# Will this change to a Trainium2 kernel pass its check?

The kernel runs 3 model parts in a row (swinl, fnetl, tinyllama) on the 8 cores of one Trainium2 chip. It is written with Tile and Bass and kept as a source tree under src/, which a build step joins into one file. The check builds it, runs it in the instruction-level simulator with the race detector on, and compares the outputs with a reference. The source before the change passes.

## The change

~~~diff
--- a/src/common/arena.py
+++ b/src/common/arena.py
@@ -8,7 +8,7 @@
     "w_mlp2": 16384,
     "w_l3": 69632,
     "out": 9216,
-    "x2": 23392,
+    "x2": 27488,
 }
 class Arena:
     def __init__(self, nc):
--- a/src/schedule.py
+++ b/src/schedule.py
@@ -94,6 +94,7 @@
     ln_mid.transposed(k)
     ln_mid.send(k, "c")
     ln_mid.to_channels(k)
+    k.rank_act = nc.scalar.partition_id()
     warm(k, 14, 7, hot(k, "w_v"))
     ln_mid.send(k, "d", k.at["h2cg"])
     k.stream.pieces(2, k.at["h2cg"], k.at["x1_1"], *(k.at[f"mix_got{m}_sent"] for m in range(3)))
@@ -145,36 +146,37 @@
     warm(k, 2, 7, hot(k))
     tokens.add(k, "red2_2", 2, 6)
     tokens.second(k, (2,), (6,), (lambda: warm(k, 2, 7, hot(k)), lambda: mlp.critical_rows(k, 2)))
+    k.pool.wait(*(k.at[f"partd{i}"] for i in range(3)))
     tokens.send_transposed(k, "z", t["y1o"][:, 2, :], 2, k.at["y1o2"], 7, k.dve)
     k.stream.until("w_dn3_3", k.at["z_sent"])
-    for i in range(3):
-        mlp.send(k, "d", i)
     ln_mid.send(k, "e")
     inputs.squares(k)
     fnetl_mlp.up(k, 0, 2, (2, 3))
     inputs.transposed(k)
     inputs.scale(k, 6)
+    for i in range(3):
+        mlp.reduce(k, i, k.at["z"])
 def last_part(k):
     down.second_half(k)
     tokens.send_rows(k, 2)
-    k.rank, k.rank_act = k.nc.sync.partition_id(), k.nc.scalar.partition_id()
+    k.rank = k.nc.sync.partition_id()
 def tinyllama(k):
     gate_up.matmuls(k, range(4))
     fnetl_mlp.down(k, 0, 0, 6, (k.act, k.act))
     fnetl_mlp.send(k, 0)
-    mlp.finish(k, "d", 2, ((32, 64), (64, 80)), k.at["y0c0"], k.at["y0c1"])
-    mlp.send_rows(k, k.at["y0c1"], k.at["y0d1"])
     down.pad(k)
     gate_up.matmuls(k, range(4, 8))
     fnetl_mlp.down(k, 1, 0, 6, (k.act, k.act))
     fnetl_mlp.send(k, 1)
+    mlp.finish_d(k, k.at["y0c0"], k.at["y0c1"])
+    mlp.send_rows(k, k.at["y0c1"], k.at["y0d"])
     mlp.up(k, "e", (2, 3, 6))
     gate_up.matmuls(k, range(8, 12))
     gate_up.matmuls(k, range(12, 16), (0,))
     gate_up.silu(k, 0)
     for i in range(2):
         mlp.down(k, "e", i, (2, 6)[i], (k.dve, k.act))
-        mlp.send(k, "e", i)
+        mlp.send(k, i)
     gate_up.matmuls(k, range(12, 16), (1,))
     gate_up.silu(k, 1)
     gate_up.transpose(k, 0, 1)
@@ -185,9 +187,9 @@
     for a in range(2):
         tokens.add(k, f"red2_{a}", a, 2 + a)
     tokens.second(k, (0, 1), (2, 3), (lambda: last_part(k), lambda: down.sums(k)))
-    mlp.finish(k, "e", 0, ((0, 32),))
+    mlp.finish_e(k, 0)
     for a in range(2):
         tokens.send_rows(k, a)
-    mlp.send_last_rows(k, k.at["y0e1"])
+    mlp.send_last_rows(k, k.at["y0e_rows"])
     down.finish(k)
 
--- a/src/swinl/ln_mid.py
+++ b/src/swinl/ln_mid.py
@@ -55,6 +55,9 @@
         k.act.wait(k.pe.mark(nc.tensor.matmul(out, lhsT=t["ones"][:], rhs=t["b_dn1"][:, 384 * n : 384 * n + 384], start=False, stop=True, skip_group_check=True)))
         dst = t["x1c"][64:128, :].rearrange("p (s j b) -> p j s b", s=8, b=16)[:, 3 * n : 3 * n + 3]
         k.at[f"x1c{n}"] = copy(k, k.act, dst, out[64:128, :].rearrange("p (j s b) -> p j s b", s=8, b=16))
-        k.give([k.at[f"x1c{n}"]], n)
     k.exchange.send("x1o", t["x1o"][:], t["x1c"][80:128, :], k.at["x1c0"], k.at["x1c1"], rearrange="R (a b) (S c) -> S (R b) a c", sizes={"a": 3, "S": 8})
+    for n in range(2):
+        k.act.wait(k.at["xn2_0"], k.at["xn2_1"])
+        k.at["x1b"] = copy(k, k.act, t["x1"][:, 384 * n : 384 * n + 384], k.arena.bank(n)[:, :384])
+        k.give([k.at["x1b"]], n)
 
--- a/src/swinl/mlp.py
+++ b/src/swinl/mlp.py
@@ -58,25 +58,29 @@
         if j % 2:
             dst, src = (t[name][:, j - 1 : j + 1, :].rearrange("p k r -> p (k r)") for name in ("redc", "partc"))
             k.exchange.send(f"redc{j // 2}", dst, src, done[-2:], rearrange="R (S b) f -> S (R b) f")
-def send(k, batch, i, *after):
-    dst, src = (k.t[name + batch][:, i, :] for name in ("red", "part"))
-    k.exchange.send(f"red{batch}{i}", dst, src, k.at[f"part{batch}{i}"], *after, rearrange="R (S b) f -> S (R b) f")
-def finish(k, batch, b0, rows, *after):
+def reduce(k, i, *after):
+    g = BATCHES["d"][0] + i
+    k.exchange.send(f"redd{i}", k.t["reds"][16 * g : 16 * g + 16, :], k.t["partd"][:, i, :], *after, reduce="R (S b) f -> S b f", op=OP.add)
+    k.sent.append(k.at[f"redd{i}"])
+def finish_d(k, *after):
+    k.dve.wait(k.at["x1b"], *(k.at[f"redd{i}_sent"] for i in range(3)), *after)
+    for rows in (slice(32, 64), slice(64, 80)):
+        k.at["y0d"] = k.dve.mark(k.nc.vector.tensor_tensor(out=k.t["y0"][rows, :], in0=k.t["reds"][rows, :], in1=k.t["x1"][rows, :], op=OP.add))
+def send(k, i):
+    dst, src = (k.t[name][:, i, :] for name in ("rede", "parte"))
+    k.exchange.send(f"rede{i}", dst, src, k.at[f"parte{i}"], rearrange="R (S b) f -> S (R b) f")
+def finish_e(k, b0):
     nc, t = k.nc, k.t
-    lo, hi = BATCHES[batch]
     k.take(b0, b0 + 1)
     for n in range(2):
         c, out = slice(384 * n, 384 * n + 384), k.arena.bank(b0 + n)[:, :384]
-        nc.tensor.matmul(out, lhsT=t["ones"][:], rhs=t["b_dn1"][:, c], start=True, stop=False)
-        for g in range(lo, hi):
-            k.pe.wait(k.at[f"red{batch}{g - lo}"])
+        for g in range(2):
+            k.pe.wait(k.at[f"rede{g}"])
             at = 128 - 16 * g
-            inst = nc.tensor.matmul(out, lhsT=t["wsel"][:, at : at + 128], rhs=t["red" + batch][:, g - lo, c], start=False, stop=g == hi - 1)
-        k.dve.wait(k.pe.mark(inst), k.at["x1s1"], *after)
-        for r0, r1 in rows:
-            done = k.dve.mark(nc.vector.tensor_tensor(out=t["y0"][r0:r1, c], in0=out[r0:r1, :], in1=t["x1"][r0:r1, c], op=OP.add))
-        k.give([done], b0 + n)
-        k.at[f"y0{batch}{n}"] = done
+            inst = nc.tensor.matmul(out, lhsT=t["wsel"][:, at : at + 128], rhs=t["rede"][:, g, c], start=g == 0, stop=g == 1)
+        k.dve.wait(k.pe.mark(inst), k.at["x1b"])
+        k.at["y0e_rows"] = k.dve.mark(nc.vector.tensor_tensor(out=t["y0"][:32, c], in0=out[:32, :], in1=t["x1"][:32, c], op=OP.add))
+        k.give([k.at["y0e_rows"]], b0 + n)
 def critical_rows(k, b0):
     nc, t = k.nc, k.t
     k.take(b0, b0 + 1)
--- a/src/swinl/plan.py
+++ b/src/swinl/plan.py
@@ -46,7 +46,7 @@
     ("h2dg", "w_in", 0, [128, 8, 6, 48], BF16),
     ("hidd", "w_in", 4608, [128, 3, 3, 128], BF16),
     ("partd", "w_in", 6912, [128, 3, 768], BF16),
-    ("redd", "w_in", 11520, [128, 3, 768], BF16),
+    ("reds", "w_in", 11520, [128, 768], BF16),
     ("rede", "w_in", 16128, [128, 2, 768], BF16),
     ("h2eg", "w_in", 0, [128, 8, 6, 32], BF16),
     ("hide", "x2", 21856, [128, 3, 2, 128], BF16),
--- a/src/tinyllama/down.py
+++ b/src/tinyllama/down.py
@@ -20,7 +20,7 @@
     for n in range(4):
         m = k.pe.mark(part(k, n, range(3, HID_TILES)))
         lane, c = (k.dve, k.act)[n % 2], slice(512 * n, 512 * n + 512)
-        lane.wait(m, *(k.at[f"redd{i}_sent"] for i in range(3)))
+        lane.wait(m)
         bank = k.arena.bank(BANKS[n])
         done = copy(k, lane, t["part3"][:, c], bank)
         k.give([done], BANKS[n])
--- a/src/tinyllama/plan.py
+++ b/src/tinyllama/plan.py
@@ -13,7 +13,7 @@
     ("th", "w_dft", 4096, [128, 704], F32),
     ("hid3", "w_dft", 6912, [128, 704], BF16),
     ("hidT3", "w_in", 4608, [128, 6, 128], BF16),
-    ("part3", "w_in", 6912, [128, 2048], BF16),
+    ("part3", "x2", 23392, [128, 2048], BF16),
     ("y2", "w_in", 21248, [128, 512], BF16),
     ("gated", "w_dft", 8704, [128, 704], F32),
     ("red3", "x2", 17760, [96, 2048], BF16),
~~~

## Review

The change moves part3 to x2, grows x2, replaces redd by reds with a reducing exchange, and moves partition_id on the scalar engine. First question: what does src/schedule.py run after line 140, up to the end, around the removed and added exchanges?

~~~text
$ cat -n src/schedule.py | sed -n '140,200p'
140	        tokens.low_part(k, a)
141	    k.stream.pieces(2, k.at["red2_2"])
142	    tokens.begin_second(k, 2, 6)
143	    for i in range(3):
144	        mlp.down(k, "d", i, (0, 4)[i % 2], (k.act, k.act))
145	    warm(k, 2, 7, hot(k))
146	    tokens.add(k, "red2_2", 2, 6)
147	    tokens.second(k, (2,), (6,), (lambda: warm(k, 2, 7, hot(k)), lambda: mlp.critical_rows(k, 2)))
148	    tokens.send_transposed(k, "z", t["y1o"][:, 2, :], 2, k.at["y1o2"], 7, k.dve)
149	    k.stream.until("w_dn3_3", k.at["z_sent"])
150	    for i in range(3):
151	        mlp.send(k, "d", i)
152	    ln_mid.send(k, "e")
153	    inputs.squares(k)
154	    fnetl_mlp.up(k, 0, 2, (2, 3))
155	    inputs.transposed(k)
156	    inputs.scale(k, 6)
157	def last_part(k):
158	    down.second_half(k)
159	    tokens.send_rows(k, 2)
160	    k.rank, k.rank_act = k.nc.sync.partition_id(), k.nc.scalar.partition_id()
161	def tinyllama(k):
162	    gate_up.matmuls(k, range(4))
163	    fnetl_mlp.down(k, 0, 0, 6, (k.act, k.act))
164	    fnetl_mlp.send(k, 0)
165	    mlp.finish(k, "d", 2, ((32, 64), (64, 80)), k.at["y0c0"], k.at["y0c1"])
166	    mlp.send_rows(k, k.at["y0c1"], k.at["y0d1"])
167	    down.pad(k)
168	    gate_up.matmuls(k, range(4, 8))
169	    fnetl_mlp.down(k, 1, 0, 6, (k.act, k.act))
170	    fnetl_mlp.send(k, 1)
171	    mlp.up(k, "e", (2, 3, 6))
172	    gate_up.matmuls(k, range(8, 12))
173	    gate_up.matmuls(k, range(12, 16), (0,))
174	    gate_up.silu(k, 0)
175	    for i in range(2):
176	        mlp.down(k, "e", i, (2, 6)[i], (k.dve, k.act))
177	        mlp.send(k, "e", i)
178	    gate_up.matmuls(k, range(12, 16), (1,))
179	    gate_up.silu(k, 1)
180	    gate_up.transpose(k, 0, 1)
181	    for a in range(2):
182	        tokens.begin_second(k, a, 2 + a)
183	    down.first_half(k)
184	    gate_up.transpose(k, 1, 4)
185	    for a in range(2):
186	        tokens.add(k, f"red2_{a}", a, 2 + a)
187	    tokens.second(k, (0, 1), (2, 3), (lambda: last_part(k), lambda: down.sums(k)))
188	    mlp.finish(k, "e", 0, ((0, 32),))
189	    for a in range(2):
190	        tokens.send_rows(k, a)
191	    mlp.send_last_rows(k, k.at["y0e1"])
192	    down.finish(k)
~~~

The file layout of src/ is not yet known. Question: which files exist under src/, and which of them could define the exchange?

~~~text
$ wc -l src/*
    1 src/NAME
  206 src/build.py
   37 src/common/arena.py
   62 src/common/consts.py
   12 src/common/exchange.py
   26 src/common/gather.py
   41 src/common/kernel.py
   22 src/common/lanes.py
   19 src/common/norm.py
   47 src/common/stream.py
    3 src/common/types.py
    4 src/common/warm.py
    4 src/fnetl/config.py
   65 src/fnetl/fourier.py
   16 src/fnetl/loads.py
   39 src/fnetl/mlp.py
   30 src/fnetl/plan.py
   30 src/fnetl/tables.py
   82 src/fnetl/tokens.py
    6 src/main.py
  192 src/schedule.py
   23 src/shards.py
   18 src/stores.py
  147 src/swinl/attention.py
    9 src/swinl/config.py
   50 src/swinl/ln_in.py
   59 src/swinl/ln_mid.py
   38 src/swinl/loads.py
   26 src/swinl/mix.py
   98 src/swinl/mlp.py
   25 src/swinl/oproj.py
   56 src/swinl/plan.py
   49 src/swinl/qkv.py
    3 src/tinyllama/config.py
   47 src/tinyllama/down.py
   46 src/tinyllama/gate_up.py
   38 src/tinyllama/inputs.py
   14 src/tinyllama/loads.py
   21 src/tinyllama/plan.py
 1711 total
~~~

The schedule shows fnetl running the removed d exchanges at lines 150 to 151 and tinyllama the finish of d at line 165; the files are listed. Next question: how does src/common/exchange.py handle sends, and which engine and semaphores does it use?

~~~text
$ cat -n src/common/exchange.py | sed -n '1,12p'
1	class Exchange:
2	    def __init__(self, k):
3	        self.k, self.n = k, 0
4	    def send(self, name, dst, src, *after, **form):
5	        k, tc = self.k, self.k.tc
6	        got, sent = tc.alloc_semaphore(f"got_{self.n}", fresh=True), tc.alloc_semaphore(f"sent_{self.n}")
7	        self.n += 1
8	        k.pool.wait(*after)
9	        i = k.nc.gpsimd.remote_dma_broadcast_einops(dst, src, remote_sem=got, local_sem=sent, **form)
10	        k.at[name] = got, i.ins.remote_sem_inc()
11	        k.at[name + "_sent"] = sent, k.nc.gpsimd.remote_dma_broadcast_local_sem_inc
12	        k.sent.append(k.at[name + "_sent"])
~~~

The change edits a tile of this plan, redd, which becomes reds. Next question: which tiles of src/swinl/plan.py lie in w_in and x2, and at what offsets?

~~~text
$ cat -n src/swinl/plan.py | sed -n '1,56p'
1	from src.common.types import BF16, F32
2	DRAM = [("y0g", [768, 768], BF16)]
3	PLAN = [
4	    ("w_q", "w_in", 0, [128, 6, 384], BF16),
5	    ("w_k", "w_in", 4608, [128, 6, 384], BF16),
6	    ("w_v", "w_in", 9216, [128, 6, 384], BF16),
7	    ("vtab", "w_in", 13824, [128, 3, 480], BF16),
8	    ("w_o", "w_o", 0, [128, 6, 768], BF16),
9	    ("w_up1", "w_mlp1", 0, [128, 6, 384], BF16),
10	    ("w_dn1", "w_mlp1", 4608, [128, 3, 768], BF16),
11	    ("colb", "const", 1152, [128, 48], BF16),
12	    ("rows", "const", 1248, [6, 128], BF16),
13	    ("cols", "const", 1504, [128, 60], F32),
14	    ("b_o", "const", 1760, [1, 768], BF16),
15	    ("b_dn1", "const", 3296, [1, 768], BF16),
16	    ("st1", "const", 4832, [128, 2, 12], F32),
17	    ("mv1", "const", 4928, [128, 2, 4], F32),
18	    ("mx", "const", 4960, [128, 6, 4], F32),
19	    ("rs", "const", 5056, [128, 3, 8], F32),
20	    ("st2", "const", 5152, [128, 12], F32),
21	    ("mv2", "const", 5216, [128, 4], F32),
22	    ("xw", "w_in", 16704, [128, 2, 768], BF16),
23	    ("p", "w_in", 19776, [128, 2, 4, 256], BF16),
24	    ("xn", "w_l3", 0, [128, 2, 768], BF16),
25	    ("hT", "w_l3", 3072, [128, 6, 256], BF16),
26	    ("qT", "w_l3", 6144, [128, 3, 256], BF16),
27	    ("kT", "w_l3", 7680, [128, 3, 256], BF16),
28	    ("v", "w_l3", 9216, [128, 2, 12, 33], BF16),
29	    ("pT", "w_l3", 25088, [128, 4, 8, 128], BF16),
30	    ("mix", "w_l3", 14912, [128, 3, 2, 128], BF16),
31	    ("mix_got", "w_l3", 17984, [128, 3, 2, 128], BF16),
32	    ("mixT", "w_l3", 19520, [128, 2, 3, 4, 32], BF16),
33	    ("x_own", "w_l3", 33280, [128, 768], BF16),
34	    ("x_got", "w_l3", 21056, [128, 768], BF16),
35	    ("b_v", "w_l3", 24128, [1, 384], BF16),
36	    ("x1", "x2", 0, [128, 768], F32),
37	    ("xn2", "x2", 3072, [128, 768], BF16),
38	    ("y0", "x2", 4608, [128, 768], BF16),
39	    ("h2c", "x2", 6144, [128, 6, 48], BF16),
40	    ("h2d", "x2", 6720, [128, 6, 48], BF16),
41	    ("h2e", "x2", 7296, [128, 6, 32], BF16),
42	    ("h2cg", "w_l3", 45056, [128, 8, 6, 48], BF16),
43	    ("hidc", "w_l3", 49664, [128, 3, 3, 128], BF16),
44	    ("partc", "w_l3", 51968, [128, 6, 384], BF16),
45	    ("redc", "w_l3", 56576, [128, 6, 384], BF16),
46	    ("h2dg", "w_in", 0, [128, 8, 6, 48], BF16),
47	    ("hidd", "w_in", 4608, [128, 3, 3, 128], BF16),
48	    ("partd", "w_in", 6912, [128, 3, 768], BF16),
49	    ("redd", "w_in", 11520, [128, 3, 768], BF16),
50	    ("rede", "w_in", 16128, [128, 2, 768], BF16),
51	    ("h2eg", "w_in", 0, [128, 8, 6, 32], BF16),
52	    ("hide", "x2", 21856, [128, 3, 2, 128], BF16),
53	    ("parte", "w_dft", 27648, [128, 2, 768], BF16),
54	    ("x1c", "w_o", 0, [128, 768], BF16),
55	    ("y0ge", "out", 0, [128, 2, 768], BF16),
56	]
~~~

The change moves part3 here. Next question: which tiles of src/tinyllama/plan.py lie in x2 and w_in, and at what offsets?

~~~text
$ cat -n src/tinyllama/plan.py | sed -n '1,21p'
1	from src.common.types import BF16, F32
2	PLAN = [
3	    ("w_gate", "w_l3", 0, [128, 16, 704], BF16),
4	    ("w_up3", "w_l3", 22528, [128, 16, 704], BF16),
5	    ("w_dn3", "w_l3", 45056, [128, 6, 2048], BF16),
6	    ("g_rows", "const", 7168, [16, 128], BF16),
7	    ("g_col", "const", 7424, [128, 16], F32),
8	    ("ms", "const", 7488, [128, 8], F32),
9	    ("rms_own", "w_dft", 32320, [128, 2], F32),
10	    ("rms", "w_dft", 32352, [128, 2], F32),
11	    ("square", "w_dft", 32384, [128, 128], BF16),
12	    ("hT3", "w_dft", 0, [128, 16, 128], BF16),
13	    ("th", "w_dft", 4096, [128, 704], F32),
14	    ("hid3", "w_dft", 6912, [128, 704], BF16),
15	    ("hidT3", "w_in", 4608, [128, 6, 128], BF16),
16	    ("part3", "w_in", 6912, [128, 2048], BF16),
17	    ("y2", "w_in", 21248, [128, 512], BF16),
18	    ("gated", "w_dft", 8704, [128, 704], F32),
19	    ("red3", "x2", 17760, [96, 2048], BF16),
20	    *((f"y2g{n}", "x2", 7680 + 1024 * n, [128, 512], BF16) for n in range(4)),
21	]
~~~

The change replaces send and finish in this file. Next question: how do up, down, send and finish in src/swinl/mlp.py read and write the tiles and banks?

~~~text
$ cat -n src/swinl/mlp.py | sed -n '1,80p'
1	from src.common.gather import to_rank0
2	from src.common.lanes import copy
3	from src.common.types import ACT, OP
4	from src.swinl.config import BATCHES, HIDDEN_TILES
5	from src.swinl.ln_in import col
6	def up(k, batch, banks):
7	    nc, t = k.nc, k.t
8	    lo, hi = BATCHES[batch]
9	    blocks, arrivals = hi - lo, k.at[f"h2{batch}g"]
10	    w = t["w_up1"][:].rearrange("p k (c m) -> p k m c", m=HIDDEN_TILES)
11	    k.pe.wait(k.at["w_up1"])
12	    step = 6 // len(arrivals)
13	    outs, last = [], {}
14	    for i, arrived in enumerate(arrivals):
15	        for m in range(HIDDEN_TILES):
16	            if i == 0:
17	                k.take(banks[m])
18	                outs.append(k.arena.bank(banks[m])[:, : 128 * blocks])
19	            k.pe.wait(arrived)
20	            for kt in range(step * i, step * i + step):
21	                last[m] = nc.tensor.matmul(outs[m], lhsT=w[:, kt, m, :], rhs=t[f"h2{batch}g"][:, :, kt, :], start=kt == 0, stop=kt == 5)
22	            if i == len(arrivals) - 1:
23	                gelu(k, batch, m, outs[m], k.pe.mark(last[m]), banks[m])
24	def gelu(k, batch, m, out, ready, bank):
25	    blocks = BATCHES[batch][1] - BATCHES[batch][0]
26	    k.act.wait(ready)
27	    dst = k.t["hid" + batch][:, m].rearrange("p a (r b) -> p r a b", b=16)
28	    src = out.rearrange("p (r a b) -> p r a b", a=blocks, b=16)
29	    k.at[f"hid{batch}{m}"] = k.act.mark(k.nc.scalar.activation(dst, src, ACT.Gelu_apprx_tanh, bias=col(k, "b_up", m)))
30	    k.give([k.at[f"hid{batch}{m}"]], bank)
31	def down(k, batch, i, b0, lanes):
32	    nc, t = k.nc, k.t
33	    k.pe.wait(k.at["w_dn1"], *(k.at[f"hid{batch}{m}"] for m in range(HIDDEN_TILES)))
34	    k.take(b0, b0 + 1)
35	    done = []
36	    for n, lane in enumerate(lanes):
37	        out = k.arena.bank(b0 + n)[:, :384]
38	        for m in range(HIDDEN_TILES):
39	            inst = nc.tensor.matmul(out, lhsT=t["hid" + batch][:, m, i, :], rhs=t["w_dn1"][:, m, 384 * n : 384 * n + 384], start=m == 0, stop=m == 2)
40	        lane.wait(k.pe.mark(inst))
41	        done.append(copy(k, lane, t["part" + batch][:, i, 384 * n : 384 * n + 384], out))
42	        k.give([done[n]], b0 + n)
43	    k.at[f"part{batch}{i}"] = done
44	def down_channels(k, banks):
45	    nc, t = k.nc, k.t
46	    k.pe.wait(k.at["w_dn1"], *(k.at[f"hidc{m}"] for m in range(HIDDEN_TILES)))
47	    done = []
48	    for j in range(6):
49	        b = banks[j % len(banks)]
50	        k.take(b)
51	        out = k.arena.bank(b)[:, :384]
52	        for m in range(HIDDEN_TILES):
53	            inst = nc.tensor.matmul(out, lhsT=t["w_dn1"][:, m, 128 * j : 128 * j + 128], rhs=t["hidc"][:, m].rearrange("p a r -> p (a r)"), start=m == 0, stop=m == 2)
54	        lane = (k.dve, k.act)[j % 2]
55	        lane.wait(k.pe.mark(inst))
56	        done.append(copy(k, lane, t["partc"][:, j, :], out))
57	        k.give(done[-1:], b)
58	        if j % 2:
59	            dst, src = (t[name][:, j - 1 : j + 1, :].rearrange("p k r -> p (k r)") for name in ("redc", "partc"))
60	            k.exchange.send(f"redc{j // 2}", dst, src, done[-2:], rearrange="R (S b) f -> S (R b) f")
61	def send(k, batch, i, *after):
62	    dst, src = (k.t[name + batch][:, i, :] for name in ("red", "part"))
63	    k.exchange.send(f"red{batch}{i}", dst, src, k.at[f"part{batch}{i}"], *after, rearrange="R (S b) f -> S (R b) f")
64	def finish(k, batch, b0, rows, *after):
65	    nc, t = k.nc, k.t
66	    lo, hi = BATCHES[batch]
67	    k.take(b0, b0 + 1)
68	    for n in range(2):
69	        c, out = slice(384 * n, 384 * n + 384), k.arena.bank(b0 + n)[:, :384]
70	        nc.tensor.matmul(out, lhsT=t["ones"][:], rhs=t["b_dn1"][:, c], start=True, stop=False)
71	        for g in range(lo, hi):
72	            k.pe.wait(k.at[f"red{batch}{g - lo}"])
73	            at = 128 - 16 * g
74	            inst = nc.tensor.matmul(out, lhsT=t["wsel"][:, at : at + 128], rhs=t["red" + batch][:, g - lo, c], start=False, stop=g == hi - 1)
75	        k.dve.wait(k.pe.mark(inst), k.at["x1s1"], *after)
76	        for r0, r1 in rows:
77	            done = k.dve.mark(nc.vector.tensor_tensor(out=t["y0"][r0:r1, c], in0=out[r0:r1, :], in1=t["x1"][r0:r1, c], op=OP.add))
78	        k.give([done], b0 + n)
79	        k.at[f"y0{batch}{n}"] = done
80	def critical_rows(k, b0):
~~~

The change adds copies into x1 at the end of this file. Next question: which engine and bank held x1 and the bias sum in src/swinl/ln_mid.py before, and who waits for x1s1?

~~~text
$ cat -n src/swinl/ln_mid.py | sed -n '1,59p'
1	from src.common import norm
2	from src.common.lanes import copy
3	from src.common.types import ACT, BF16, OP
4	from src.swinl.config import BATCHES, EPS
5	from src.swinl.ln_in import col
6	def normalize(k):
7	    nc, t = k.nc, k.t
8	    for n in range(2):
9	        y = k.arena.bank(n)[:, :384]
10	        k.dve.wait(k.at[f"x1_{n}"])
11	        m = k.dve.mark(nc.vector.bn_stats(out=t["st2"][:, 6 * n : 6 * n + 6], in_=y))
12	        k.act.wait(m)
13	        k.at[f"x1s{n}"] = k.act.mark(nc.scalar.copy(t["x1"][:, 384 * n : 384 * n + 384], y))
14	        k.give([k.at[f"x1s{n}"]], n)
15	    ready = norm.finish(k, t["st2"][:], t["mv2"][:], EPS, m)
16	    m = norm.shift(k, t["mv2"][:], ready)
17	    k.act.wait(m, k.at["x1s1"])
18	    k.at["xn2_1"] = k.act.mark(nc.scalar.activation(t["xn2"][:, 384:], t["x1"][:, 384:], ACT.Identity, bias=t["mv2"][:, 2:3], scale=t["mv2"][:, 1:2]))
19	    k.dve.wait(k.at["x1s0"])
20	    k.at["xn2_0"] = k.dve.mark(nc.vector.tensor_scalar(out=t["xn2"][:, :384], in0=t["x1"][:, :384], scalar1=t["mv2"][:, 0:1], scalar2=t["mv2"][:, 1:2], op0=OP.subtract, op1=OP.mult))
21	def transposed(k):
22	    nc, t = k.nc, k.t
23	    banks = []
24	    xn = t["xn2"][:].rearrange("p (c k) -> p k c", k=6)
25	    k.pe.wait(k.at["xn2_0"], k.at["xn2_1"])
26	    for half in range(2):
27	        b = 2 + half
28	        k.take(b)
29	        pt = k.arena.bank(b, dtype=BF16).rearrange("p (k c) -> p k c", c=128)
30	        for j in range(3):
31	            kt = 3 * half + j
32	            inst = nc.tensor.transpose(pt[:, j, :], xn[:, kt, :], t["ident"][:])
33	        (k.dve, k.act)[half].wait(k.pe.mark(inst), k.at["cols"])
34	        banks.append(pt)
35	    for batch, (lo, hi) in BATCHES.items():
36	        for j in range(3):
37	            src, dst = [b[:, j, 16 * lo : 16 * hi] for b in banks], t["h2" + batch]
38	            a = k.dve.mark(nc.vector.tensor_scalar(out=dst[:, j, :], in0=src[0], scalar1=col(k, "g_m", j), scalar2=col(k, "b_m", j), op0=OP.mult, op1=OP.add))
39	            b = k.act.mark(nc.scalar.activation(dst[:, 3 + j, :], src[1], ACT.Identity, bias=col(k, "b_m", 3 + j), scale=col(k, "g_m", 3 + j)))
40	        k.at["h2" + batch] = [a, b]
41	    k.give([a], 2)
42	    k.give([b], 3)
43	def send(k, batch, *after):
44	    src, dst, marks = k.t["h2" + batch], k.t[f"h2{batch}g"], k.at["h2" + batch]
45	    parts = ((0, 3, marks[:1]), (3, 6, marks[1:])) if batch == "c" else ((0, 6, marks),)
46	    for i, (lo, hi, ready) in enumerate(parts):
47	        out = dst[:, :, lo:hi, :].rearrange("p r k c -> p r (k c)")
48	        k.exchange.send(f"h2{batch}g{i}", out, src[:, lo:hi, :].rearrange("p k c -> p (k c)"), ready, *after, repeat="R p c -> S p R c")
49	    k.at[f"h2{batch}g"] = [k.at[f"h2{batch}g{i}"] for i in range(len(parts))]
50	def to_channels(k):
51	    nc, t = k.nc, k.t
52	    for n in range(2):
53	        k.pe.wait(k.at[f"x1s{n}"], k.at["colb"])
54	        out = k.arena.bank(n)[:, :384]
55	        k.act.wait(k.pe.mark(nc.tensor.matmul(out, lhsT=t["ones"][:], rhs=t["b_dn1"][:, 384 * n : 384 * n + 384], start=False, stop=True, skip_group_check=True)))
56	        dst = t["x1c"][64:128, :].rearrange("p (s j b) -> p j s b", s=8, b=16)[:, 3 * n : 3 * n + 3]
57	        k.at[f"x1c{n}"] = copy(k, k.act, dst, out[64:128, :].rearrange("p (j s b) -> p j s b", s=8, b=16))
58	        k.give([k.at[f"x1c{n}"]], n)
59	    k.exchange.send("x1o", t["x1o"][:], t["x1c"][80:128, :], k.at["x1c0"], k.at["x1c1"], rearrange="R (a b) (S c) -> S (R b) a c", sizes={"a": 3, "S": 8})
~~~

Hazards after these lines: the reduce form, where finish_d waits for redd_sent; x1 overwritten with the bias while others may read it or add the bias again; part3 now at x2 23392, where hide ends at 21856 + 1536 = 23392; banks 0 and 1 held longer; partd and pool order. Question: what do critical_rows and the row sends read?

~~~text
$ cat -n src/swinl/mlp.py | sed -n '80,98p'
80	def critical_rows(k, b0):
81	    nc, t = k.nc, k.t
82	    k.take(b0, b0 + 1)
83	    k.pe.wait(k.at["xrow"], k.at["consts"])
84	    for n in range(2):
85	        out = k.arena.bank(b0 + n)[:, :384]
86	        for a in range(3):
87	            at = 128 - 16 * (5 + a)
88	            x = t["xrow"][:, a].rearrange("b r (j c) -> b j r c", c=16)[:, 3 * n : 3 * n + 3]
89	            inst = nc.tensor.matmul(out, lhsT=t["wsel"][:16, at : at + 128], rhs=x, start=a == 0, stop=a == 2)
90	        k.act.wait(k.pe.mark(inst))
91	        k.at[f"y0c{n}"] = copy(k, k.act, t["y0"][64:128, 384 * n : 384 * n + 384], out[64:128, :])
92	        k.give([k.at[f"y0c{n}"]], b0 + n)
93	def send_rows(k, *after):
94	    rows = k.dram["y0g"][:, :].rearrange("(g r b) c -> r g b c", r=8, b=16)
95	    own = [(rows[0][g - 2], k.t["y0"][16 * g : 16 * g + 16, :]) for g in range(2, 8)]
96	    to_rank0(k, "y0g", lambda r: [(rows[r], k.t["y0"][32:128, :])], own, *after)
97	def send_last_rows(k, *after):
98	    k.exchange.send("y0e", k.t["y0ge"][:], k.t["y0"][:32, :], *after, repeat="R (g b) c -> S (R b) g c", sizes={"g": 2})
~~~

Exchange line 9 passes the form on to remote_dma_broadcast_einops. The reducing form must be handled by the library as well. Next question: where in lib/concourse is remote_dma_broadcast_einops defined?

~~~text
$ grep -rnE 'remote_dma_broadcast_einops|sbuf_base|def remote_sem_inc|remote_dma_broadcast_local_sem_inc|def partition_id|def _remote_dma_reduce|remote_dma_reduce' lib/concourse
(library or docs, not printed)
~~~

The change takes the redd_sent wait out of src/tinyllama/down.py, which holds the part3 use. Next question: what orders the write of part3 and red3 against other tiles in x2?

~~~text
$ cat -n src/tinyllama/down.py | sed -n '1,47p'
1	from src.common.lanes import copy
2	from src.common.types import OP
3	from src.tinyllama.config import HID_TILES
4	BANKS = (6, 7, 0, 1)
5	SUM = 4
6	def part(k, n, tiles):
7	    nc, t = k.nc, k.t
8	    for m in tiles:
9	        w = 64 if m == HID_TILES - 1 else 128
10	        inst = nc.tensor.matmul(k.arena.bank(BANKS[n]), lhsT=t["hidT3"][:w, m, :], rhs=t["w_dn3"][:w, m, 512 * n : 512 * n + 512], start=m == 0, stop=m == HID_TILES - 1)
11	    return inst
12	def first_half(k):
13	    k.take(*BANKS)
14	    k.pe.wait(k.at["hidT3_0"], k.at["w_dn3_0"], k.at["w_dn3_1"])
15	    for n in range(4):
16	        part(k, n, range(3))
17	def second_half(k):
18	    t = k.t
19	    k.pe.wait(k.at["hidT3_1"], *(k.at[f"w_dn3_{i}"] for i in range(4)))
20	    for n in range(4):
21	        m = k.pe.mark(part(k, n, range(3, HID_TILES)))
22	        lane, c = (k.dve, k.act)[n % 2], slice(512 * n, 512 * n + 512)
23	        lane.wait(m, *(k.at[f"redd{i}_sent"] for i in range(3)))
24	        bank = k.arena.bank(BANKS[n])
25	        done = copy(k, lane, t["part3"][:, c], bank)
26	        k.give([done], BANKS[n])
27	        k.exchange.send(f"red3_{n}", t["red3"][:, c], t["part3"][32:, c], done, rearrange="R (S b) f -> S (R b) f")
28	def pad(k):
29	    for n in range(4):
30	        k.at["y2g_zero"] = k.pool.mark(k.nc.gpsimd.memset(k.t[f"y2g{n}"][:32, :], 0.0))
31	def sums(k):
32	    nc, t = k.nc, k.t
33	    k.take(SUM)
34	    y = k.arena.bank(SUM)
35	    for n in range(4):
36	        k.pe.wait(k.at[f"red3_{n}"])
37	        rows = slice(32 * n, 32 * n + 32)
38	        m = k.pe.mark(nc.tensor.matmul(y[rows, :], lhsT=t["wsel12"][:], rhs=t["red3"][:, 512 * n : 512 * n + 512], start=True, stop=True, skip_group_check=True))
39	        k.act.wait(m)
40	        done = copy(k, k.act, t["y2"][rows, :], y[rows, :])
41	        k.exchange.send(f"y2g_{n}", t[f"y2g{n}"][32:, :], t["y2"][32 * n : 32 * n + 12, :], done, repeat="R b f -> S (R b) f")
42	def finish(k):
43	    nc, t = k.nc, k.t
44	    for n in range(4):
45	        got, z = t[f"y2g{n}"][:], t["z_rows"][:, 512 * (n % 2) : 512 * (n % 2) + 512]
46	        k.dve.wait(k.at[f"y2g_{n}"], k.at["y2g_zero"], k.at["y1g2"])
47	        k.at[f"y2_{n}"] = k.dve.mark(nc.vector.tensor_tensor(out=got, in0=got, in1=z, op=OP.add))
~~~

src/schedule.py line 148 sends z. Next question: how do the sends in src/fnetl/tokens.py wait, and what stands on the pool engine between the partd wait and the z send?

~~~text
$ cat -n src/fnetl/tokens.py | sed -n '1,80p'
1	from src.common import norm
2	from src.common.lanes import copy
3	from src.common.types import BF16, OP
4	def window(k, h):
5	    return k.t["wsel"][:, 128 - 16 * h : 256 - 16 * h]
6	def eps(k, bank):
7	    k.nc.tensor.matmul(k.arena.bank(bank)[:, 128:130], lhsT=k.t["ones_f"][:], rhs=k.t["eps_row"][:, :2], start=False, stop=False, skip_group_check=True)
8	def begin_first(k, a, bank):
9	    nc, t = k.nc, k.t
10	    k.take(bank)
11	    k.pe.wait(k.at["xrow"], k.at["consts"], k.at["mean8"], k.at["eps_row"])
12	    x = t["xrow"][:, a].rearrange("b r (j c) -> b j r c", c=16)
13	    for h in range(8):
14	        nc.tensor.matmul(k.arena.bank(bank)[:, :128], lhsT=window(k, h)[:16], rhs=x[:, h], start=h == 0, stop=False, skip_group_check=True)
15	def begin_second(k, a, bank):
16	    nc, t = k.nc, k.t
17	    k.take(bank)
18	    k.pe.wait(k.at[f"x1hi{a}"], k.at[f"x1lo{a}"], k.at["rows2"])
19	    v = k.arena.bank(bank)[:, :128]
20	    nc.tensor.matmul(v, lhsT=t["blk8"][:], rhs=t["rows2"][:, 4, :], start=True, stop=False, skip_group_check=True)
21	    for name in ("x1hi", "x1lo"):
22	        nc.tensor.matmul(v, lhsT=t["ident"][:], rhs=t[name][:, a, :], start=False, stop=False, skip_group_check=True)
23	def add(k, name, a, bank):
24	    nc, t = k.nc, k.t
25	    eps(k, bank)
26	    k.pe.wait(k.at[name])
27	    for h in range(8):
28	        inst = nc.tensor.matmul(k.arena.bank(bank)[:, :128], lhsT=window(k, h), rhs=t["red2"][:, a, 128 * h : 128 * h + 128], start=False, stop=h == 7, skip_group_check=True)
29	    k.at[f"v_{name}"] = k.pe.mark(inst)
30	def normalize(k, tiles, meanwhile):
31	    nc, t = k.nc, k.t
32	    v = {a: k.arena.bank(bank) for _, a, bank, _, _ in tiles}
33	    mv = {a: t["mv3"][:, a, :] for a in v}
34	    ready, rstd, done = {}, {}, []
35	    for name, a, *_ in tiles:
36	        k.dve.wait(k.at[f"v_{name}"], k.at["gains"])
37	        k.dve.then(nc.vector.bn_stats(out=t["st3"][:, a, :], in_=v[a][:, :128]))
38	        k.dve.then(nc.vector.bn_aggr(out=mv[a][:, 0:2], in_=t["st3"][:, a, :]))
39	        ready[a] = k.dve.mark(nc.vector.scalar_tensor_tensor(out=mv[a][:, 1:2], in0=mv[a][:, 0:1], scalar=mv[a][:, 0:1], in1=mv[a][:, 1:2], op0=OP.mult, op1=OP.add))
40	    meanwhile[0]()
41	    for a in v:
42	        k.pe.wait(ready[a])
43	        ready[a] = k.pe.mark(nc.tensor.matmul(v[a][:, 128:130], lhsT=t["mean8"][:], rhs=mv[a][:, 0:2], start=False, stop=True, skip_group_check=True))
44	    meanwhile[1]()
45	    for a in v:
46	        k.dve.wait(ready[a])
47	        k.dve.then(nc.vector.tensor_copy(mv[a][:, 2:4], v[a][:, 128:130]))
48	        m = k.dve.mark(nc.vector.scalar_tensor_tensor(out=mv[a][:, 4:5], in0=mv[a][:, 2:3], scalar=mv[a][:, 2:3], in1=mv[a][:, 3:4], op0=OP.mult, op1=OP.subtract, reverse1=True))
49	        rstd[a] = norm.rsqrt(k, mv[a][:, 5:6], mv[a][:, 4:5], m)
50	    for _, a, bank, i, _ in tiles:
51	        m = k.dve.mark(nc.vector.scalar_tensor_tensor(out=t["t1"][:, a, :], in0=v[a][:, :128], scalar=mv[a][:, 2:3], in1=t["gains"][:, i, :], op0=OP.subtract, op1=OP.mult))
52	        k.give([m], bank)
53	    for _, a, _, i, out in tiles:
54	        k.dve.wait(m, rstd[a])
55	        done.append(k.dve.mark(nc.vector.scalar_tensor_tensor(out=out, in0=t["t1"][:, a, :], scalar=mv[a][:, 5:6], in1=t["gains"][:, i + 1, :], op0=OP.mult, op1=OP.add)))
56	    return done
57	def nothing():
58	    pass
59	def first(k, blocks, banks, meanwhile=(nothing, nothing)):
60	    done = normalize(k, [(f"yf{a}", a, bank, 0, k.t["x1hi"][:, a, :]) for a, bank in zip(blocks, banks)], meanwhile)
61	    k.at.update({f"x1hi{a}": m for a, m in zip(blocks, done)})
62	def second(k, blocks, banks, meanwhile=(nothing, nothing)):
63	    done = normalize(k, [(f"red2_{a}", a, bank, 2, k.t["y1o"][:, a, :]) for a, bank in zip(blocks, banks)], meanwhile)
64	    k.at.update({f"y1o{a}": m for a, m in zip(blocks, done)})
65	def low_part(k, a):
66	    nc, t = k.nc, k.t
67	    m = k.dve.mark(nc.vector.scalar_tensor_tensor(out=t["x1f"][:, a, :], in0=t["t1"][:, a, :], scalar=t["mv3"][:, a, 5:6], in1=t["gains"][:, 1, :], op0=OP.mult, op1=OP.add))
68	    k.dve.wait(m, k.at[f"x1hi{a}"])
69	    k.at[f"x1lo{a}"] = k.dve.mark(nc.vector.tensor_tensor(out=t["x1lo"][:, a, :], in0=t["x1f"][:, a, :], in1=t["x1hi"][:, a, :], op=OP.subtract))
70	def send_transposed(k, name, src, a, ready, bank, lane):
71	    nc, t = k.nc, k.t
72	    k.take(bank)
73	    k.pe.wait(ready)
74	    pt = k.arena.bank(bank, dtype=BF16)[:, :128]
75	    m = k.pe.mark(nc.tensor.transpose(pt, src, t["ident"][:]))
76	    lane.wait(m)
77	    done = copy(k, lane, t["xTo"][:, a, :], pt)
78	    k.give([done], bank)
79	    k.exchange.send(name, t["xT"][:, a], t["xTo"][:, a, :], done, repeat="R p f -> S p R f")
80	def send_rows(k, a, *after):
~~~

Next question: what does lib/concourse/tile.py say in lines 630 to 709 about the local semaphore of the reduce form?

~~~text
$ cat -n lib/concourse/tile.py | sed -n '630,709p'
(library or docs, not printed)
~~~

tile.py 648 to 651, on a collective block's sends with local_sem=, says that a reduce= broadcast reads the sources of the peers and writes the own output, and that the end of this write shows only on the local_sem= slot. The kernel makes the same broadcast directly on gpsimd, so redd_sent likely guards reds. The sum's rounding and the instruction cost of the early partition_id were not shown and stay open. Does the check on the changed kernel pass?

## Verdict

1. The change sums the d parts by a reducing DMA into reds, folds the bias into x1, and moves part3 and the row sends.
2. A reduce reads peer partd. Each Pool waits for its partd marks before sending z, and reduces after receiving z, so all sources are ready. Its local semaphore likely marks the landed sum, as tile.py 648 to 651 has it for a collective block's reduce= broadcast with local_sem=; finish_d waits for it.
3. down.py 23 guarded partd by redd_sent. part3 now occupies x2 23392 to 27488; hide ends at 21856 + 1536 = 23392 and red3 at 17760 + 4096 = 21856. reds starts at 11520, where partd ends at 6912 + 4608.
4. Banks 0 and 1 hold x1 plus bias after to_channels. The second copy follows xn2_0 and xn2_1 and precedes give. finish_d and finish_e wait for x1b and add no bias; critical_rows already carried it through x1c.
5. Waiting for z needs only work ahead of each core's z send, so no cycle appears. h2eg follows the red2_2 arrivals, through y1o2 and z.
6. Open: reduce encoding limits, bf16 rounding and the early partition_id; the weightiest, rounding and encoding, likely hold.

Forecast: passes.

## The check

~~~text
tile_stack_swinl_fnetl_tinyllama.py: 37 modules, 1552 lines
Relative error of output 0 in the simulator: 4.323e-03
Relative error of output 1 in the simulator: 5.455e-03
Relative error of output 2 in the simulator: 6.889e-03
1 passed
~~~

## What the pass rests on

The check passed, with relative errors of 4.3e-03 to 6.9e-03. The safety rests on the reduce not starting before every peer's partd is ready. Question: what do the steps of src/tinyllama/inputs.py between the z send and the reduces make Pool wait for?

~~~text
$ cat -n src/tinyllama/inputs.py | sed -n '1,38p'
1	from src.common import norm
2	from src.common.types import ACT, BF16, OP
3	from src.tinyllama.config import EPS
4	ORDER = tuple(range(16))
5	def gain(k, bank):
6	    nc, t = k.nc, k.t
7	    k.take(bank)
8	    k.pe.wait(k.at["g_rows"], k.at["ident"])
9	    pt = k.arena.bank(bank, dtype=BF16)[:, :16]
10	    k.dve.wait(k.pe.mark(nc.tensor.transpose(pt, t["g_rows"][:], t["ident"][:16, :16])))
11	    k.at["g_col"] = k.dve.mark(nc.vector.tensor_copy(t["g_col"][:], pt))
12	    k.give([k.at["g_col"]], bank)
13	def transposed(k):
14	    nc, t = k.nc, k.t
15	    k.dve.wait(k.at["z"], k.at["g_col"], k.at["yf_mm0_1"], k.at["yf_mm1_1"])
16	    for kt in ORDER:
17	        h = kt % 8
18	        src, g = t["xT"][:, 2, :, 16 * h : 16 * h + 16], t["g_col"][:, kt : kt + 1]
19	        dst = t["hT3"][:, kt, :].rearrange("p (r b) -> p r b", b=16)
20	        k.at[f"hT3_{kt}"] = k.dve.mark(nc.vector.tensor_scalar_mul(dst, src, g))
21	def squares(k):
22	    k.act.wait(k.at["y1o2"])
23	    k.at["squares"] = k.act.mark(k.nc.scalar.activation(k.t["square"][:], k.t["y1o"][:, 2, :], ACT.Square, accum_out=k.t["ms"][:, 0:1]))
24	def scale(k, bank):
25	    nc, t = k.nc, k.t
26	    ms, own = t["ms"], t["rms_own"]
27	    k.take(bank)
28	    k.pe.wait(k.at["squares"])
29	    out = k.arena.bank(bank)[:, :1]
30	    m = k.pe.mark(nc.tensor.matmul(out, lhsT=t["mean8"][:], rhs=ms[:, 0:1], start=True, stop=True))
31	    k.dve.wait(m)
32	    m = k.dve.mark(nc.vector.tensor_scalar(out=ms[:, 1:2], in0=out, scalar1=1.0 / 128, scalar2=EPS, op0=OP.mult, op1=OP.add))
33	    k.give([m], bank)
34	    r = norm.rsqrt(k, ms[:, 2:3], ms[:, 1:2], m)
35	    k.dve.wait(r)
36	    k.dve.then(nc.vector.tensor_scalar_mul(own[:, 0:1], ms[:, 2:3], 0.5))
37	    m = k.dve.mark(nc.vector.tensor_tensor(out=own[:, 1:2], in0=ms[:, 2:3], in1=own[:, 0:1], op=OP.mult))
38	    k.exchange.send("rms", t["rms"][:], own[:16, :], m, repeat="R b f -> S (R b) f")
~~~

The normalization before the z send may run on the engine that writes partd, which would hide a missing wait. Question: which lanes does src/common/norm.py use for its reciprocal square root, and does DVE wait on Act there?

~~~text
$ cat -n src/common/norm.py | sed -n '1,19p'
1	from src.common.types import OP
2	def stats(k, st, chunks, *after):
3	    k.dve.wait(*after)
4	    for i, x in enumerate(chunks):
5	        m = k.dve.mark(k.nc.vector.bn_stats(out=st[:, 6 * i : 6 * i + 6], in_=x))
6	    return m
7	def finish(k, st, mv, eps, m):
8	    nc = k.nc
9	    k.dve.wait(m)
10	    k.dve.then(nc.vector.bn_aggr(out=mv[:, 0:2], in_=st))
11	    m = k.dve.mark(nc.vector.tensor_scalar_add(mv[:, 1:2], mv[:, 1:2], eps))
12	    return rsqrt(k, mv[:, 1:2], mv[:, 1:2], m)
13	def rsqrt(k, out, x, *after):
14	    k.pool.wait(*after)
15	    n = x.shape[0]
16	    return k.pool.mark(k.nc.gpsimd.tensor_tensor(out=out, in0=x, in1=k.t["neg_half"][:n, 0:1], op=OP.pow))
17	def shift(k, mv, *after):
18	    k.dve.wait(*after)
19	    return k.dve.mark(k.nc.vector.scalar_tensor_tensor(out=mv[:, 2:3], in0=mv[:, 0:1], scalar=-1.0, in1=mv[:, 1:2], op0=OP.mult, op1=OP.mult))
~~~

Pool may also issue loads or waits for the stream between the z send and the reduces. Question: on which lane does src/common/stream.py wait, and could it order Pool after z arrivals?

~~~text
$ cat -n src/common/stream.py | sed -n '1,47p'
1	RING = 3
2	HEAD = 13
3	PIECE = 4096
4	class Stream:
5	    def __init__(self, k):
6	        self.k, self.n, self.queue, self.begun = k, 0, [], []
7	        self.ring = [k.tc.alloc_semaphore(f"load_{i}") for i in range(RING + HEAD)]
8	    def add(self, loads):
9	        for name, dst, src in loads:
10	            rows = dst.shape[1] if len(dst.shape) == 3 else 1
11	            step = rows
12	            while step > 1 and 2 * step * dst.shape[-1] > PIECE:
13	                step = -(-step // 2)
14	            for lo in range(0, rows, step):
15	                hi = min(lo + step, rows)
16	                part = (dst, src) if rows == 1 else (dst[:, lo:hi, :], src[:, lo:hi, :])
17	                self.queue.append((name if hi == rows else None, *part))
18	    def until(self, last, *after):
19	        self.k.sp.wait(*after)
20	        while self.issue() != last:
21	            pass
22	    def pieces(self, n, *after):
23	        self.k.sp.wait(*after)
24	        for _ in range(n):
25	            self.issue()
26	    def issue(self):
27	        k = self.k
28	        name, dst, src = self.queue.pop(0)
29	        i, turn = (RING + self.n, 0) if self.n < HEAD else ((self.n - HEAD) % RING, (self.n - HEAD) // RING)
30	        self.n += 1
31	        if turn:
32	            k.sp.wait((self.ring[i], 16 * turn))
33	        k.nc.sync.dma_start(out=dst, in_=src).then_inc(self.ring[i], 16)
34	        self.begun.append((self.ring[i], 16 * (turn + 1)))
35	        if name:
36	            k.at[name], self.begun = self.begun, []
37	        return name
38	class Side:
39	    def __init__(self, k, lane, name):
40	        self.k, self.lane, self.name, self.n = k, lane, name, 0
41	    def load(self, parts, *after):
42	        sem = self.k.tc.alloc_semaphore(f"{self.name}_{self.n}")
43	        self.n += 1
44	        self.lane.wait(*after)
45	        for dst, src in parts:
46	            self.lane.e.dma_start(out=dst, in_=src).then_inc(sem, 16)
47	        return sem, 16 * len(parts)
~~~

norm.py 14 to 16 runs rsqrt on Pool, after DVE waited for z, so Pool follows z even without its explicit wait; inputs.py makes PE follow Act through squares, which covers the own partd alone. The stream waits on the sync engine. Does removing the partd wait before the z send expose peers' reads?

The reduce of each core reads partd in all peers. Their readiness travels with z: Pool waits for the three partd marks before it sends z, and a core reduces after z arrived. Without this wait, z rests on the DVE copy of the transpose, which follows PE but not the last Act copies into partd tiles 1 and 2. Later steps order only a core's own Act copies before its Pool. A peer's remote read should then have no order with those Act writes, which the race detector should report.

~~~diff
--- a/src/schedule.py
+++ b/src/schedule.py
@@ -146,7 +146,6 @@
     warm(k, 2, 7, hot(k))
     tokens.add(k, "red2_2", 2, 6)
     tokens.second(k, (2,), (6,), (lambda: warm(k, 2, 7, hot(k)), lambda: mlp.critical_rows(k, 2)))
-    k.pool.wait(*(k.at[f"partd{i}"] for i in range(3)))
     tokens.send_transposed(k, "z", t["y1o"][:, 2, :], 2, k.at["y1o2"], 7, k.dve)
     k.stream.until("w_dn3_3", k.at["z_sent"])
     ln_mid.send(k, "e")
~~~

Likely a data race: RaceCondition from the race detector in the run, between the reduce's remote read of partd in a peer and that peer's Act copy into partd; the build likely succeeds.

~~~text
tile_stack_swinl_fnetl_tinyllama.py: 37 modules, 1551 lines
E   concourse.bass_interp.WorkerRaceCondition: Worker process crashed during simulation: 1 (exit code 1), 2 (exit code 1), 3 (exit code 1), 4 (exit code 1), 5 (exit code 1), 6 (exit code 1), 7 (exit code 1)
E   Worker 1 raised bass_rust.RaceCondition: Multi-core race on timed_kernel/partd_151: prior op issued by core 0, current op issued by core 6 (detected on core 0)
E   READ(timed_kernel/partd_151) without proper synchronization with prior op WRITE(timed_kernel/partd_151) which is core 0 Activation instruction #86, but this READ is only synchronized with core 0 Activation instructions through #85.
E   Prior Instruction I-1473 : ACT TensorCopy wait:S[pe_lane]>=91 out=[dt.bfloat16@timed_kernel/partd_151_set+768:[[2304, 128], [1, 384]]] in=[dt.float32@arena_psum_set+2048:[[4096, 128], [1, 384]]]  update:S[act_lane]++1 layer=timed_kernel
E   Current Instruction I-1641 :  PL RemoteDMABroadcastHostgenTriggerAnt out=[dt.bfloat16@timed_kernel/reds_152_set+36864:[[768, 16], [1, 768]]] in=[dt.bfloat16@timed_kernel/partd_151_set+768:[[2304, 128], [1, 768]]] contiguous_bytes=1536 remote_sem=177 remote_sem_name=got_23 local_sem_update=SyncUpdate(sync_type='semaphore', id=178, ant_name='sent_23', update_mode='sem-add-imm', update_value=16, update_reg=None) src_stride_d=4194304 src_stride_i=262144 src_stride_j=0 dst_stride_s=0 dst_stride_i=262144 dst_stride_j=0 dim_i=16 dim_j=1 dst_shared=False cce=1 cce_dtype=6 replica_group_size=8 port_peer_only=False  layer=timed_kernel
E   Prior WRITE AP: PhysicalAccessPattern(ap=[[2304, 128], [1, 384]], offset=768, dtype=dt.bfloat16, dynamic_ap_info=None, memref='timed_kernel/partd_151', memsetref='timed_kernel/partd_151_set', shape_register=None, bass_ap=None)
E   Current READ AP: PhysicalAccessPattern(ap=[[2304, 16], [1, 768]], offset=221952, dtype=dt.bfloat16, dynamic_ap_info=None, memref='timed_kernel/partd_151', memsetref='timed_kernel/partd_151_set', shape_register=None, bass_ap=None)
E   Shadow view of prior WRITE:1272
E   Shadow view of current READ:1344
E   Prior Instruction Traceback:
E     File "test_sim_stack_swinl_fnetl_tinyllama.py", line 1161, in test_tile_stack_swinl_fnetl_tinyllama
E       _rtest()
E     File "test_sim_stack_swinl_fnetl_tinyllama.py", line 867, in test_tile_stack_swinl_fnetl_tinyllama
E       _ret = tile_stack_swinl_fnetl_tinyllama_kernel(tc, ins, outs)
E     File "src/main.py:6, in tile_stack_swinl_fnetl_tinyllama_kernel
E       schedule__run(tc, ins, outs)
E     File "src/schedule.py:28, in schedule__run
E       schedule__fnetl(k)
E     File "src/schedule.py:145, in schedule__fnetl
E       swinl_mlp__down(k, "d", i, (0, 4)[i % 2], (k.act, k.act))
E     File "src/swinl/mlp.py:41, in swinl_mlp__down
E       done.append(common_lanes__copy(k, lane, t["part" + batch][:, i, 384 * n : 384 * n + 384], out))
E     File "src/common/lanes.py:22, in common_lanes__copy
E       return lane.mark(k.nc.scalar.copy(dst, src) if lane is k.act else k.nc.vector.tensor_copy(dst, src))
E   Current Instruction Traceback:
E     File "test_sim_stack_swinl_fnetl_tinyllama.py", line 1161, in test_tile_stack_swinl_fnetl_tinyllama
E       _rtest()
E     File "test_sim_stack_swinl_fnetl_tinyllama.py", line 867, in test_tile_stack_swinl_fnetl_tinyllama
E       _ret = tile_stack_swinl_fnetl_tinyllama_kernel(tc, ins, outs)
E     File "src/main.py:6, in tile_stack_swinl_fnetl_tinyllama_kernel
E       schedule__run(tc, ins, outs)
E     File "src/schedule.py:28, in schedule__run
E       schedule__fnetl(k)
E     File "src/schedule.py:157, in schedule__fnetl
E       swinl_mlp__reduce(k, i, k.at["z"])
E     File "src/swinl/mlp.py:63, in swinl_mlp__reduce
E       k.exchange.send(f"redd{i}", k.t["reds"][16 * g : 16 * g + 16, :], k.t["partd"][:, i, :], *after, reduce="R (S b) f -> S b f", op=common_types__OP.add)
E     File "src/common/exchange.py:9, in send
E       i = k.nc.gpsimd.remote_dma_broadcast_einops(dst, src, remote_sem=got, local_sem=sent, **form)
E     File "concourse/bass.py", line 830, in remote_dma_broadcast_einops
E   (The other workers' errors are in this exception's `raised`, and on stderr.)
1 failed
~~~

## Why

In the changed kernel, a core's reduce in src/swinl/mlp.py reads partd in its peers. In src/schedule.py Pool waits for its own three partd marks before it sends z, and the reduces are issued after z has arrived, so z carries the readiness of partd across cores. The run without that Pool wait bears this out: RaceCondition named core 0's Act write of partd (#86) and a reduce issued by core 6, synchronized only through #85. The runs do not isolate the move of part3, the bias in x1, the redd_sent waits or the explicit wait for z. Before the change Pool waited for the partd marks before sending partd, and in the version that passed before sending z, which the peers' reduces followed; without that wait the run raced.

Read before the verdict: src/schedule.py:140-200, src/common/exchange.py:1-12, src/swinl/plan.py:1-56, src/tinyllama/plan.py:1-21, src/swinl/mlp.py:1-80, src/swinl/ln_mid.py:1-59, src/swinl/mlp.py:80-98, src/tinyllama/down.py:1-47, src/fnetl/tokens.py:1-80, lib/concourse/tile.py:630-709.
